# Will this change to a Trainium2 kernel pass its check?

The kernel runs 3 model parts in a row (tinystar, lstm, stablelm) on the 8 cores of one Trainium2 chip. It is written with Tile and Bass and kept as a source tree under src/, which a build step joins into one file. The check builds it, runs it in the instruction-level simulator with the race detector on, and compares the outputs with a reference. The source before the change passes.

## The change

~~~diff
--- a/src/duet.py
+++ b/src/duet.py
@@ -51,19 +51,17 @@
     def spread(self, g):
         return lambda s: self.decode.spread(s, g)
     def pieces(self):
-        low, high = (0, 1), (2, 3)
+        every = range(4)
         return (
-            (self.second_drive, self.pump(2), self.drive(1, low), self.turn(2)),
-            (self.drive(1, high), self.own_inputs, self.columns, self.pump(2), self.drive(2, low)),
-            (self.product(0), self.drive(2, (2,)), self.first_rows, self.pump(2), self.drive(2, (3,)),
-             self.turned_rows(0), self.turn(2), self.warm(4)),
-            (self.statistics, self.drive(3, range(4), (0,))),
-            (self.own_columns, self.qkv(0), self.drive(3, range(4), (1,)), self.turn(2)),
-            (self.turn(2), self.pump(4), self.qkv(1), self.turn(1), self.rotate, self.turn(1), self.warm(4)),
-            (self.product(1), self.queries, self.decode.prepare, self.pump(2), self.turn(4), self.scores(0), self.turned_rows(1),
-             self.scores(1), self.rows(0)),
-            (self.pump(4), self.product(2), self.rows(1), self.scores(2), self.weigh(0), self.weigh(1),
-             self.turned_rows(2), self.scores(3), self.rows(2, 3), self.spread(0), self.spread(1)),
+            (self.second_drive, self.pump(2), self.drive(1, every), self.turn(2)),
+            (self.drive(2, every), self.own_inputs, self.columns, self.pump(3), self.turn(2)),
+            (self.product(0), self.first_rows, self.pump(3), self.turned_rows(0), self.turn(2), self.warm(7)),
+            (self.statistics, self.pump(2), self.drive(3, every)),
+            (self.own_columns, self.pump(2), self.qkv(0), self.qkv(1), self.rotate),
+            (self.product(1), self.queries, self.decode.prepare, self.pump(4), self.scores(0), self.turned_rows(1)),
+            (self.scores(1), self.scores(2), self.rows(0, 1), self.weigh(0), self.weigh(1)),
+            (self.pump(4), self.product(2), self.scores(3), self.turned_rows(2), self.rows(2, 3), self.weigh(2), self.weigh(3), self.spread(0),
+             self.spread(1)),
         )
     def sends(self):
         ls, sl, gather = self.ls, self.sl, self.exchange.gather
@@ -79,9 +77,7 @@
             start.start_state(s, arena, c, ls)
             c.table(s, Act.Exp)
             load.small(s, self.ins, sl, self.vectors)
-            s.sp.wait(s.act, s.act.n)
-            self.stream.pump(s, 2)
-            self.keys.turn(s, 4)
+            self.keys.turn(s, 6)
         for n, (pieces, sends) in enumerate(zip(self.pieces(), self.sends())):
             steps.run(lanes, arena, c, ls, n, self.exchange, pieces, sends)
             if n == 3:
@@ -106,9 +102,6 @@
     def mix(self):
         d = self.decode
         with Section(self.lanes, "mix") as s:
-            self.stream.pump(s, len(self.stream.loads) - self.stream.sent)
-            d.weigh(s, 2)
-            d.weigh(s, 3)
             d.mix(s, 0)
             self.product(3)(s)
             d.new_weights(s, 0)
--- a/src/lstm/steps.py
+++ b/src/lstm/steps.py
@@ -1,4 +1,5 @@
 from src.common.order import Section
+from src.common.warm import warm
 from src.lstm import cell
 def run(lanes, arena, c, p, n, exchange, pieces, after):
     i, t = divmod(n, 2)
@@ -7,6 +8,8 @@
         if n == 0:
             state = p.h0t
             cell.back(s, arena, p, 0, 0, state)
+            warm(s, arena, 4, c.ident[:], p.w_back[:, 0, :], 8)
+            s.done(s.pe, c.ident)
             cell.drive(s, arena, c, p, 0, (0, 1, 2), (0,))
             first = most = s.pe.n
             cell.drive(s, arena, c, p, 0, (3,), (0,))
--- a/src/schedule.py
+++ b/src/schedule.py
@@ -32,7 +32,7 @@
     start = [c0.over(slots[6]), h0a.over(slots[0]), h0b.over(slots[1]), *rest]
     heads = [*(half.over(slots[0]) for half in w_q), *(half.over(slots[1]) for half in w_k)]
     w_v = [half.over(slots[6]) for half in w_v]
-    return [*first, *second[:3], *keys[:9], *second[3:], *values[:2], w_back, w_in, *keys[9:], *start, *heads[:2], *w_v, *heads[2:], *values[2:12], *w_o, *values[12:]]
+    return [*first, second[0], *keys[:4], *second[1:3], *keys[4:6], *second[3:], *values[:2], w_back, w_in, *keys[6:], *start, *heads[:2], *w_v, *heads[2:], *values[2:12], *w_o, *values[12:]]
 def run(tc, ins, outs):
     nc = tc.nc
     arena, lanes = Arena(nc), Lanes(tc, DMAS)
@@ -47,6 +47,6 @@
     buffers = [*(t[:] for t in (*ts.kvall, *ts.htx, ts.partx, *ls.xt, *ls.state, sl.x, *sl.mixall, *sl.y2all)), *outputs.buffers()]
     with Exchange(tc, SENDS, buffers) as exchange:
         hand_over = lambda s, ready: lstm_start.turned(s, arena, c, ls, ready)
-        tinystar.run(lanes, arena, c, ts, stream, exchange, ins, vectors, ls.y0, hand_over, lambda s: keys.turn(s, 14))
+        tinystar.run(lanes, arena, c, ts, stream, exchange, ins, vectors, ls.y0, hand_over, lambda s: keys.turn(s, 20))
         Duet(lanes, arena, c, ls, sl, keys, stream, exchange, ins, vectors).run(outputs)
 
--- a/src/stablelm/attend.py
+++ b/src/stablelm/attend.py
@@ -2,7 +2,7 @@
 from src.common.types import P, Act, Alu, Axis
 from src.stablelm.config import CHUNK, E, HEADS, OWN, PARTS, PER, SCALE
 from src.stablelm.heads import regroup
-SCORES, MIX = (4, 5, 0, 1), (2, 3, 4, 5)
+SCORES = MIX = (4, 5, 0, 1)
 class Decode:
     def __init__(self, nc, arena, c, p):
         self.nc, self.arena, self.c, self.p = nc, arena, c, p
@@ -120,8 +120,8 @@
         rows = slice(half * 64, half * 64 + 64)
         for g in (2 * half, 2 * half + 1):
             self.follow(s, s.pe, "taken", g)
-        s.claim(s.pe, half)
-        ps = self.arena.bank(half)[rows, 0:OWN]
+        s.claim(s.pe, 2 + half)
+        ps = self.arena.bank(2 + half)[rows, 0:OWN]
         for h in range(HEADS):
             last = nc.tensor.matmul(ps[:, h * E:(h + 1) * E], lhsT=p.m1[:, h, rows], rhs=p.stack[:], start=h == 0, stop=h == 3, skip_group_check=True)
         n = s.pe.mark(last)
@@ -138,7 +138,7 @@
         out = self.arena.bank16(7)[:, 0:P]
         n = moves.turn(s, self.c, out, [p.mixb[rows, u * P:(u + 1) * P] for u in range(2)], rows)
         s.give(7, s.dve, moves.copy_after(s, s.dve, p.mixt[half][:].rearrange("p u b -> p (u b)"), out, (s.pe, n)))
-        s.done(s.pe, p.m1, p.stack, p.mixb, self.c.ident, self.arena.pairs[0], self.arena.pairs[3])
+        s.done(s.pe, p.m1, p.stack, p.mixb, self.c.ident, self.arena.pairs[1], self.arena.pairs[3])
         s.hand(s.dve, p.mixt[half])
-        s.done(s.dve, p.mix32, p.mixb, p.stat, p.qkv, self.arena.pairs[0], self.arena.pairs[3])
+        s.done(s.dve, p.mix32, p.mixb, p.stat, p.qkv, self.arena.pairs[1], self.arena.pairs[3])
 
--- a/src/stablelm/heads.py
+++ b/src/stablelm/heads.py
@@ -44,6 +44,7 @@
     nc = s.lanes.nc
     x = p.qkv[:, 0:2 * OWN].rearrange("p (h t r) -> p h t r", h=2 * HEADS, r=ROT)[:, :, 0:2, :]
     a, b = (p.rot[:, i, :].rearrange("p (h t r) -> p h t r", t=2, r=ROT) for i in range(2))
+    s.claim(s.dve, "qkv")
     s.dve.wait_self()
     s.dve.mark(nc.vector.tensor_tensor(a, x, p.cs[:, 0:2, :].unsqueeze(1).to_broadcast([P, 2 * HEADS, 2, ROT]), Alu.mult))
     for t in range(2):
--- a/src/tinystar/layers.py
+++ b/src/tinystar/layers.py
@@ -7,12 +7,12 @@
         exchange.gather(p.kvall[l][:], p.kv[:])
         if l == 0:
             start.later(lanes, arena, c, p, ins, gap, vectors)
-        attend.run(lanes, arena, c, p, l, stream, (7, 10)[l])
+        attend.run(lanes, arena, c, p, l, stream, (9, 11)[l])
         if l == 0:
             start.second_vectors(lanes, arena, c, p)
             lanes.nc.gpsimd.memset(p.qt[E:E + 1, :, :], 0.0)
         if l == 0:
-            ffn.run(lanes, arena, c, p, l, stream, exchange, (5, 4, 2))
+            ffn.run(lanes, arena, c, p, l, stream, exchange, (0, 4, 2))
         else:
-            ffn.run(lanes, arena, c, p, l, stream, exchange, (3, 10, 0), y, tail, beside)
+            ffn.run(lanes, arena, c, p, l, stream, exchange, (0, 13, 0), y, tail, beside)
 
~~~

## Review

The diff adds s.claim(s.dve, "qkv") in src/stablelm/heads.py, moves bank claims in src/stablelm/attend.py and drops a wait in src/duet.py. Which lines of src define or use claim and give, and which of them use the key "qkv"?

~~~text
$ grep -rnE 'claim\(|give\(|def (done|hand|follow|wait_self|mark)|"qkv"' src
src/tinystar/project.py:35:        s.claim(s.pe, 2 + n)
src/tinystar/project.py:46:            s.give(2 + n, lane)
src/tinystar/attend.py:16:    def claim(self, *banks):
src/tinystar/attend.py:37:        self.claim(bank, *([bank + 1] if m > 1 else []))
src/tinystar/attend.py:58:        self.claim(3)
src/tinystar/attend.py:70:        self.claim(bank)
src/tinystar/attend.py:91:            self.claim(bank)
src/tinystar/attend.py:112:        self.claim(3)
src/common/norm.py:21:    s.claim(s.pe, bank)
src/common/warm.py:2:    s.claim(s.pe, bank)
src/common/stream.py:14:            s.give(t.name, s.pe)
src/common/stream.py:37:            s.claim(s.sp, *load.names)
src/common/order.py:4:    def mark(self, inst, by=1):
src/common/order.py:12:    def wait_self(self):
src/common/order.py:42:    def done(self, lane, *tensors):
src/common/order.py:45:    def hand(self, lane, *tensors, skip=0):
src/common/order.py:52:    def give(self, what, lane, n=None):
src/common/order.py:54:    def claim(self, lane, *what):
src/lstm/project.py:14:    s.claim(s.pe, bank)
src/lstm/project.py:23:    s.give(bank, s.dve)
src/lstm/project.py:24:    s.give("yt", s.dve, n)
src/lstm/project.py:29:    s.claim(s.pe, bank, "yt")
src/lstm/project.py:31:    s.give(bank, s.act, moves.copy_after(s, s.act, p.y1[i][:].rearrange("p t u -> p (t u)"), ps, (s.pe, n)))
src/lstm/project.py:37:    s.claim(s.pe, bank, "yt")
src/lstm/project.py:39:    s.give(bank, s.dve, moves.copy_after(s, s.dve, p.first[:], ps, (s.pe, n)))
src/lstm/cell.py:12:    s.claim(s.pe, ("gates", i % 2))
src/lstm/cell.py:32:    s.give(p.w_back.name, s.pe)
src/lstm/cell.py:49:    s.give(("gates", i % 2), s.act, out)
src/stablelm/attend.py:12:    def follow(self, s, lane, *key):
src/stablelm/attend.py:22:        s.claim(s.pe, bank)
src/stablelm/attend.py:25:            s.claim(s.pe, ("turned", keys.name))
src/stablelm/attend.py:35:            s.give(keys.name, s.pe)
src/stablelm/attend.py:60:        s.give(SCORES[g], s.act)
src/stablelm/attend.py:89:        s.claim(s.pe, bank)
src/stablelm/attend.py:109:            s.give(MIX[g], lane)
src/stablelm/attend.py:116:        s.claim(s.pe, 6)
src/stablelm/attend.py:117:        s.give(6, s.dve, regroup(s, self.p, self.arena.bank(6), self.p.stat[:, 5, :], self.p.stat[:, 6, :], half, rows))
src/stablelm/attend.py:123:        s.claim(s.pe, half)
src/stablelm/attend.py:130:        s.claim(s.dve, "qkv")
src/stablelm/attend.py:136:        s.claim(s.pe, 7)
(53 lines in all)
~~~

The list shows give and claim defined at src/common/order.py lines 52 and 54 and a "qkv" claim at src/stablelm/attend.py:130; 53 lines exist and the part beyond 40 was cut. What do claim, give, done and hand do in src/common/order.py, above all when a key is claimed twice or given twice?

~~~text
$ cat -n src/common/order.py | sed -n '1,75p'
1	class Lane:
2	    def __init__(self, engine, sem):
3	        self.engine, self.sem, self.n, self.seen = engine, sem, 0, {}
4	    def mark(self, inst, by=1):
5	        inst.then_inc(self.sem, by)
6	        self.n += by
7	        return self.n
8	    def wait(self, other, n):
9	        if n > self.seen.get(other, 0):
10	            self.engine.wait_ge(other.sem, n)
11	            self.seen[other] = n
12	    def wait_self(self):
13	        self.wait(self, self.n)
14	class Lanes:
15	    def __init__(self, tc, dmas):
16	        nc = tc.nc
17	        self.tc, self.nc = tc, nc
18	        self.spare = [tc.alloc_semaphore(f"dma{i}") for i in range(dmas)]
19	        self.pe = Lane(nc.tensor, tc.alloc_semaphore("lane_pe"))
20	        self.act = Lane(nc.scalar, tc.alloc_semaphore("lane_act"))
21	        self.dve = Lane(nc.vector, tc.alloc_semaphore("lane_dve"))
22	        self.pool = Lane(nc.gpsimd, tc.alloc_semaphore("lane_pool"))
23	        self.sp = Lane(nc.sync, None)
24	        self.dmas = []
25	    def dma(self):
26	        lane = Lane(None, self.spare.pop(0))
27	        self.dmas.append(lane)
28	        return lane
29	class Section:
30	    def __init__(self, lanes, name):
31	        self.lanes, self.name, self.keys, self.credits, self.arrivals = lanes, name, {}, {}, {}
32	        self.ends, self.hands, self.banks = {}, [], {}
33	        self.pe, self.act, self.dve, self.pool, self.sp = lanes.pe, lanes.act, lanes.dve, lanes.pool, lanes.sp
34	    def _all(self):
35	        return [self.pe, self.act, self.dve, self.pool, self.sp, *self.lanes.dmas]
36	    def __enter__(self):
37	        for lane in self._all():
38	            lane.n, lane.seen = 0, {}
39	        self.guard = self.lanes.tc.tile_critical(name=self.name, done=self.keys)
40	        self.guard.__enter__()
41	        return self
42	    def done(self, lane, *tensors):
43	        self.banks.update({(lane, t.name): (lane.n, t) for t in tensors if t.name.startswith("banks")})
44	        self.ends.setdefault(lane, {}).update((t.name, t) for t in tensors if not t.name.startswith("banks"))
45	    def hand(self, lane, *tensors, skip=0):
46	        self.hands.append((lane, lane.n + skip, tensors))
47	    def alone(self, c, lane, *tensors):
48	        self.hand(lane, *tensors)
49	        lane.mark(lane.engine.copy(c.spark[:], c.minus_half[:]) if lane is self.act else lane.engine.engine_nop())
50	    def early(self, lane, *tensors):
51	        lane.engine.clobber_nop([lane.engine.lower_ap(t[:]) for t in tensors])
52	    def give(self, what, lane, n=None):
53	        self.credits.setdefault(what, []).append((lane, lane.n if n is None else n))
54	    def claim(self, lane, *what):
55	        for one in what:
56	            for other, n in self.credits.pop(one, ()):
57	                lane.wait(other, n)
58	    def arrived(self, lane, tensor):
59	        for dma, n in self.arrivals.get(tensor.name, ()):
60	            lane.wait(dma, n)
61	    def load(self, lane, out, in_, *tensors, engine=None, run=None):
62	        cap = {"max_dma_last_dim": run} if run else {}
63	        n = lane.mark((engine or self.lanes.nc.sync).dma_start(out=out, in_=in_, **cap), 16)
64	        if tensors:
65	            self.done(lane, *tensors)
66	        return n
67	    def __exit__(self, *args):
68	        if args[0] is None:
69	            for (lane, _), (n, bank) in self.banks.items():
70	                self.keys.setdefault((lane.sem, n), []).append(bank[:])
71	            for lane, n, tensors in self.hands:
72	                self.keys.setdefault((lane.sem, min(n, lane.n)), []).extend(t[:] for t in tensors)
73	            for lane in self._all():
74	                if lane.n:
75	                    self.keys.setdefault((lane.sem, lane.n), []).extend(t[:] for t in self.ends.get(lane, {}).values())
~~~

Lines 52-58 show that claim pops the key's credits and waits on each, so an ungiven key waits on nothing; line 31 starts every section with empty credits. Following the diff's hunk, which engines write and read p.qkv in src/stablelm/heads.py, and who gives "qkv"?

~~~text
$ cat -n src/stablelm/heads.py | sed -n '1,75p'
1	from src.common import moves, norm
2	from src.common.types import P, Alu, Axis
3	from src.stablelm.config import BATCH, E, EPS, GROUPS, HEADS, KT, OWN, PER, ROT
4	def halves(p):
5	    x = p.x[:].rearrange("b r n -> b (r n)")
6	    return [x[:, h * 512:(h + 1) * 512] for h in range(2)]
7	def statistics(s, p):
8	    norm.stats(s, halves(p), p, EPS)
9	    s.hand(s.dve, p.x)
10	def turned(s, arena, c, p):
11	    ready = [norm.centre(s, p.xn[:, h * 512:(h + 1) * 512], x, p) for h, x in enumerate(halves(p))]
12	    s.done(s.dve, p.mv, p.rstd, p.xn, p.x)
13	    for h, lane in enumerate((s.dve, s.act)):
14	        n = norm.turn(s, c, 6 + h, arena.bank16(6 + h), [p.xn[:, k * P:(k + 1) * P] for k in range(4 * h, 4 * h + 4)], ready[h])
15	        lane.wait(s.pe, n)
16	        scaled(s, lane, arena, p, h)
17	    s.done(s.pe, p.xn, c.ident, arena.pairs[3])
18	def scaled(s, lane, arena, p, h):
19	    ps = arena.bank16(6 + h)
20	    for k in (*range(4 * h, 4 * h + 4), *range(8 + 4 * h, 12 + 4 * h)):
21	        i = k % 4
22	        norm.scale(s, lane, p.ht[:, k, :], ps[:, i * P:(i + 1) * P], p.vec[:, k:k + 1], p.vec[:, KT + k:KT + k + 1])
23	    s.give(6 + h, lane)
24	    s.give(("ht", h), lane)
25	    s.done(lane, p.ht, p.vec, arena.pairs[3])
26	def project(s, arena, c, p, n):
27	    nc = s.lanes.nc
28	    bank, cols = 6 + n % 2, slice(n * OWN, (n + 1) * OWN)
29	    s.claim(s.pe, bank)
30	    ps = arena.bank(bank)[:, 0:OWN]
31	    for h in range(2):
32	        s.claim(s.pe, ("ht", h))
33	        for k in (*range(4 * h, 4 * h + 4), *range(8 + 4 * h, 12 + 4 * h)):
34	            nc.tensor.matmul(ps, lhsT=p.ht[:, k, :], rhs=p.w[n][:, k, :], start=k == 0, stop=False)
35	    k = s.pe.mark(nc.tensor.matmul(ps, lhsT=c.ones[:, 0:P], rhs=p.bias[:, cols], start=False, stop=True))
36	    s.give(p.w[n].name, s.pe, k)
37	    lane = s.dve if n % 2 else s.act
38	    s.give(bank, lane, moves.copy_after(s, lane, p.qkv[:, cols], ps, (s.pe, k)))
39	    s.give("qkv", lane)
40	    s.hand(s.pe, p.ht)
41	    s.done(s.pe, p.w[n], p.bias, c.ones, arena.pairs[3])
42	    s.done(lane, p.qkv, arena.pairs[3])
43	def rotate(s, p):
44	    nc = s.lanes.nc
45	    x = p.qkv[:, 0:2 * OWN].rearrange("p (h t r) -> p h t r", h=2 * HEADS, r=ROT)[:, :, 0:2, :]
46	    a, b = (p.rot[:, i, :].rearrange("p (h t r) -> p h t r", t=2, r=ROT) for i in range(2))
47	    s.dve.wait_self()
48	    s.dve.mark(nc.vector.tensor_tensor(a, x, p.cs[:, 0:2, :].unsqueeze(1).to_broadcast([P, 2 * HEADS, 2, ROT]), Alu.mult))
49	    for t in range(2):
50	        one = p.cs[:, 2 + t:3 + t, :].to_broadcast([P, 2 * HEADS, ROT])
51	        s.dve.mark(nc.vector.tensor_tensor(b[:, :, t, :], x[:, :, 1 - t, :], one, Alu.mult))
52	    s.dve.wait_self()
53	    n = s.dve.mark(nc.vector.tensor_tensor(x, a, b, Alu.add))
54	    s.dve.wait_self()
55	    q, k = p.qkv[:, 0:OWN], p.qkv[:, OWN:2 * OWN]
56	    s.dve.mark(nc.vector.tensor_tensor(k, q, k, Alu.mult))
57	    s.dve.wait_self()
58	    s.dve.mark(nc.vector.tensor_reduce(p.stat[:, 7, :], k.rearrange("p (h e) -> p h e", e=E), axis=Axis.X, op=Alu.add))
59	    moves.copy_after(s, s.act, p.qd[:], q, (s.dve, n))
60	    s.done(s.dve, p.qkv, p.rot, p.cs, p.stat)
61	    s.done(s.act, p.qkv, p.qd)
62	def regroup(s, p, ps, values, out, picks, rows=slice(0, P)):
63	    nc, n = s.lanes.nc, rows.stop - rows.start
64	    spread = p.conv[:, picks, 0:n].rearrange("p (c j) -> p c j", j=PER)
65	    cols = n // PER
66	    first = rows.start // PER
67	    wide = values[:, first:first + cols].unsqueeze(2).to_broadcast([P, cols, PER])
68	    k = s.dve.mark(nc.vector.tensor_tensor(spread, wide, p.place[:].unsqueeze(1).to_broadcast([P, cols, PER]), Alu.mult))
69	    s.pe.wait(s.dve, k)
70	    k = s.pe.mark(nc.tensor.matmul(ps[rows, 0:GROUPS], lhsT=p.conv[:, picks, 0:n], rhs=p.quarter[:], start=True, stop=True))
71	    k = moves.copy_after(s, s.dve, out[rows], ps[rows, 0:GROUPS], (s.pe, k))
72	    s.done(s.pe, p.conv, p.quarter)
73	    s.done(s.dve, p.conv, p.place, p.stat)
74	    return k
75	def spread(s, arena, c, p, decode):
~~~

src/stablelm/heads.py lines 37-39 show even n copied to p.qkv by Act, odd n by DVE, each giving "qkv"; rotate at 47 waited on DVE itself, so the added claim supplies the Act wait if it shares their section. In src/duet.py, what do qkv, rotate, pump, warm, turn and the sections hold before the change?

~~~text
$ cat -n src/duet.py | sed -n '1,80p'
1	from src.common import norm
2	from src.common.order import Section
3	from src.common.types import Act
4	from src.common.warm import warm
5	from src.lstm import cell, project, start, steps
6	from src.stablelm import attend, heads, load, output
7	class Duet:
8	    def __init__(self, lanes, arena, c, ls, sl, keys, stream, exchange, ins, vectors):
9	        self.lanes, self.arena, self.c, self.ls, self.sl, self.stream, self.exchange = lanes, arena, c, ls, sl, stream, exchange
10	        self.keys, self.decode = keys, attend.Decode(lanes.nc, arena, c, sl)
11	        self.own, self.vectors, self.ins = lanes.dma(), vectors, ins
12	    def turn(self, n):
13	        return lambda s: self.keys.turn(s, n)
14	    def pump(self, n):
15	        return lambda s: self.stream.pump(s, n)
16	    def drive(self, i, quarters, step=(0, 1)):
17	        return lambda s: cell.drive(s, self.arena, self.c, self.ls, i, quarters, step)
18	    def second_drive(self, s):
19	        self.drive(0, range(4), (1,))(s)
20	    def columns(self, s):
21	        load.columns(s, self.arena, self.c, self.sl, 4)
22	    def warm(self, n):
23	        def piece(s):
24	            warm(s, self.arena, 5, self.c.ident[:], self.ls.w_back[:, 0, :], n)
25	            s.done(s.pe, self.c.ident)
26	        return piece
27	    def own_inputs(self, s):
28	        project.own_columns(s, self.c, self.ls, s.dve)
29	    def product(self, i):
30	        return lambda s: project.product(s, self.arena, self.c, self.ls, i, 7)
31	    def turned_rows(self, i):
32	        return lambda s: project.turned(s, self.arena, self.c, self.ls, i, 7)
33	    def first_rows(self, s):
34	        project.first_rows(s, self.arena, self.c, self.ls, 6)
35	    def statistics(self, s):
36	        heads.statistics(s, self.sl)
37	    def own_columns(self, s):
38	        load.own_input(s, self.c, self.sl, self.own)
39	    def qkv(self, part):
40	        return lambda s: heads.project(s, self.arena, self.c, self.sl, part)
41	    def rotate(self, s):
42	        heads.rotate(s, self.sl)
43	    def queries(self, s):
44	        heads.spread(s, self.arena, self.c, self.sl, self.decode)
45	    def scores(self, g):
46	        return lambda s: self.decode.scores(s, g)
47	    def rows(self, *groups):
48	        return lambda s: self.decode.rows(s, *groups)
49	    def weigh(self, g):
50	        return lambda s: self.decode.weigh(s, g)
51	    def spread(self, g):
52	        return lambda s: self.decode.spread(s, g)
53	    def pieces(self):
54	        low, high = (0, 1), (2, 3)
55	        return (
56	            (self.second_drive, self.pump(2), self.drive(1, low), self.turn(2)),
57	            (self.drive(1, high), self.own_inputs, self.columns, self.pump(2), self.drive(2, low)),
58	            (self.product(0), self.drive(2, (2,)), self.first_rows, self.pump(2), self.drive(2, (3,)),
59	             self.turned_rows(0), self.turn(2), self.warm(4)),
60	            (self.statistics, self.drive(3, range(4), (0,))),
61	            (self.own_columns, self.qkv(0), self.drive(3, range(4), (1,)), self.turn(2)),
62	            (self.turn(2), self.pump(4), self.qkv(1), self.turn(1), self.rotate, self.turn(1), self.warm(4)),
63	            (self.product(1), self.queries, self.decode.prepare, self.pump(2), self.turn(4), self.scores(0), self.turned_rows(1),
64	             self.scores(1), self.rows(0)),
65	            (self.pump(4), self.product(2), self.rows(1), self.scores(2), self.weigh(0), self.weigh(1),
66	             self.turned_rows(2), self.scores(3), self.rows(2, 3), self.spread(0), self.spread(1)),
67	        )
68	    def sends(self):
69	        ls, sl, gather = self.ls, self.sl, self.exchange.gather
70	        rows = lambda i: lambda: self.outputs.rows(self.exchange, ls, i)
71	        tokens, store = lambda: self.outputs.tokens(self.exchange, ls), self.outputs
72	        return ((), (tokens,), (lambda: gather(sl.x[:], ls.first[:]), store.store_tokens), (), (rows(0),), (),
73	                (rows(1), lambda: store.store_rows(0)), (rows(2),))
74	    def run(self, outputs):
75	        self.outputs = outputs
76	        lanes, arena, c, ls, sl = self.lanes, self.arena, self.c, self.ls, self.sl
77	        start.send_inputs(ls, self.exchange)
78	        with Section(lanes, "start_state") as s:
79	            start.start_state(s, arena, c, ls)
80	            c.table(s, Act.Exp)
~~~

Old pieces put qkv(0) and qkv(1) with rotate in different entries (lines 61-62); now they share one, so the claim orders DVE after Act's q copy. Open: banks 2, 3 in src/stablelm/attend.py, MIX sharing 4, 5, 0, 1, the lost Act wait, stream counts. What does run do at n == 3 and in mix, in src/duet.py?

~~~text
$ cat -n src/duet.py | sed -n '80,150p'
80	            c.table(s, Act.Exp)
81	            load.small(s, self.ins, sl, self.vectors)
82	            s.sp.wait(s.act, s.act.n)
83	            self.stream.pump(s, 2)
84	            self.keys.turn(s, 4)
85	        for n, (pieces, sends) in enumerate(zip(self.pieces(), self.sends())):
86	            steps.run(lanes, arena, c, ls, n, self.exchange, pieces, sends)
87	            if n == 3:
88	                norm.power(lanes, c, sl, self.exchange.cc.last_trigger)
89	                with Section(lanes, "centre") as s:
90	                    heads.turned(s, arena, c, sl)
91	        self.mix()
92	        outputs.rows(self.exchange, ls, 3)
93	        for half in range(2):
94	            self.exchange.gather(sl.mixall[half][:].rearrange("p r u b -> p r (u b)"), sl.mixt[half][:].rearrange("p u b -> p (u b)"))
95	        for i in range(1, 4):
96	            outputs.store_rows(i)
97	        with Section(lanes, "warm") as s:
98	            warm(s, arena, 0, self.c.ident[:], sl.w[2][:, 0:2, :], 5)
99	            s.done(s.pe, sl.w[2], self.c.ident)
100	        for half in range(2):
101	            output.run(lanes, arena, sl, half)
102	            rows = slice(half * 64, half * 64 + 64)
103	            self.exchange.to_first(sl.y2all[half][rows], sl.y2[half][rows], lambda r: sl.y2all[half][rows, r, :])
104	        for half in range(2):
105	            outputs.store_last(sl.y2all[half], half)
106	    def mix(self):
107	        d = self.decode
108	        with Section(self.lanes, "mix") as s:
109	            self.stream.pump(s, len(self.stream.loads) - self.stream.sent)
110	            d.weigh(s, 2)
111	            d.weigh(s, 3)
112	            d.mix(s, 0)
113	            self.product(3)(s)
114	            d.new_weights(s, 0)
115	            d.mix(s, 1)
116	            self.turned_rows(3)(s)
117	            d.spread(s, 2)
118	            d.take(s, 0)
119	            d.take(s, 1)
120	            self.qkv(2)(s)
121	            d.finish(s, 0)
122	            d.spread(s, 3)
123	            d.mix(s, 2)
124	            d.mix(s, 3)
125	            d.new_weights(s, 1)
126	            d.take(s, 2)
127	            d.take(s, 3)
128	            d.finish(s, 1)
129	            s.sp.wait(s.dve, s.dve.n)
~~~

Lines 106-128 of src/duet.py show the mix order: d.mix(0), product(3), new_weights, mix(1), spread(2), take, qkv(2), finish(0), later mix(2), mix(3); weigh(2), weigh(3) stood before d.mix(0), after the pump, and now move to entry 7. Which banks, credits and buffers do scores, weigh and spread in src/stablelm/attend.py use?

~~~text
$ cat -n src/stablelm/attend.py | sed -n '1,80p'
1	from src.common import moves
2	from src.common.types import P, Act, Alu, Axis
3	from src.stablelm.config import CHUNK, E, HEADS, OWN, PARTS, PER, SCALE
4	from src.stablelm.heads import regroup
5	SCORES, MIX = (4, 5, 0, 1), (2, 3, 4, 5)
6	class Decode:
7	    def __init__(self, nc, arena, c, p):
8	        self.nc, self.arena, self.c, self.p = nc, arena, c, p
9	        self.counts = {}
10	    def note(self, s, lane, *key):
11	        self.counts.setdefault((s, *key), []).append((lane, lane.n))
12	    def follow(self, s, lane, *key):
13	        for other, n in self.counts.get((s, *key), ()):
14	            lane.wait(other, n)
15	    def prepare(self, s):
16	        for px in self.p.px:
17	            s.dve.mark(self.nc.vector.memset(px[:], 0.0))
18	        self.note(s, s.dve, "cleared")
19	        s.done(s.dve, *self.p.px)
20	    def scores(self, s, g):
21	        nc, p, bank = self.nc, self.p, SCORES[g]
22	        s.claim(s.pe, bank)
23	        ps = self.arena.bank(bank)[:, 0:P].rearrange("p (h b) -> p h b", b=PER)
24	        for keys in p.keys[PARTS * g:PARTS * (g + 1)]:
25	            s.claim(s.pe, ("turned", keys.name))
26	        self.follow(s, s.pe, "queries")
27	        for b in range(g * PER, (g + 1) * PER):
28	            keys = p.keys[b // CHUNK]
29	            for t in range(2):
30	                last = nc.tensor.matmul(ps[:, :, b % PER], lhsT=keys[:, b % CHUNK, :, t], rhs=p.qx[:, t, :, b], start=b % PER + t == 0,
31	                                        stop=b % PER + t == PER, skip_group_check=True)
32	        s.pe.mark(last)
33	        self.note(s, s.pe, "scored", g)
34	        for keys in p.keys[PARTS * g:PARTS * (g + 1)]:
35	            s.give(keys.name, s.pe)
36	        s.done(s.pe, p.qx, self.arena.pairs[bank // 2], *p.keys[PARTS * g:PARTS * (g + 1)])
37	    def turned_scores(self, g):
38	        return self.arena.bank(SCORES[g])[:, P:2 * P]
39	    def rows(self, s, *groups):
40	        p, counts = self.p, []
41	        for g in groups:
42	            self.follow(s, s.act, "scored", g)
43	            counts.append(moves.copy(s, s.act, p.scores[:, g, :], self.arena.bank(SCORES[g])[:, 0:P]))
44	            s.done(s.act, p.scores, self.arena.pairs[SCORES[g] // 2])
45	        for g, n in zip(groups, counts):
46	            s.pe.wait(s.act, n)
47	            s.pe.mark(self.nc.tensor.transpose(self.turned_scores(g), p.scores[:, g, :], self.c.ident32[:]))
48	            self.note(s, s.pe, "rows", g)
49	            s.done(s.pe, p.scores, self.arena.pairs[SCORES[g] // 2], self.c.ident32)
50	    def weigh(self, s, g):
51	        nc, p, pair = self.nc, self.p, self.arena.pairs[SCORES[g] // 2]
52	        col = lambda i: p.stat[:, i, g:g + 1]
53	        self.follow(s, s.dve, "rows", g)
54	        s.dve.mark(nc.vector.reduce_max(col(1), self.turned_scores(g), axis=Axis.X))
55	        s.dve.wait_self()
56	        n = s.dve.mark(nc.vector.tensor_scalar(col(1), col(1), col(0), -SCALE, Alu.max, Alu.mult))
57	        s.act.wait(s.dve, n)
58	        s.act.mark(nc.scalar.activation(p.weights[:, g, :], self.turned_scores(g), Act.Exp, bias=col(1), scale=SCALE, accum_out=col(3)))
59	        s.act.mark(nc.scalar.activation(col(2), col(0), Act.Exp, bias=col(1), scale=SCALE))
60	        s.give(SCORES[g], s.act)
61	        self.note(s, s.act, "weighed", g)
62	        s.done(s.dve, p.stat, pair)
63	        s.done(s.act, p.stat, p.weights, pair)
64	    def spread(self, s, g):
65	        nc, p = self.nc, self.p
66	        col = lambda i: p.stat[:, i, g:g + 1]
67	        self.follow(s, s.dve, "weighed", g)
68	        s.dve.mark(nc.vector.tensor_tensor(col(4), col(3), col(2), Alu.add))
69	        s.dve.wait_self()
70	        s.dve.mark(nc.vector.reciprocal(col(4), col(4)))
71	        s.dve.wait_self()
72	        s.dve.mark(nc.vector.tensor_scalar(p.weights[:, g, :], p.weights[:, g, :], col(4), None, Alu.mult))
73	        s.dve.mark(nc.vector.tensor_tensor(col(5), col(2), col(4), Alu.mult))
74	        s.dve.wait_self()
75	        s.dve.mark(nc.vector.transpose(p.back[:, g, :], p.weights[:, g, :]))
76	        s.dve.wait_self()
77	        src = p.back[:, g, :].rearrange("p (r s b) -> p r s b", r=2, s=2)
78	        out = p.px[g][:].rearrange("p r (h s) b -> p h r s b", s=2)
79	        s.act.wait(s.dve, s.dve.n)
80	        self.follow(s, s.act, "cleared")
~~~

The mix order in src/duet.py left open which credits guard the banks that MIX names once it equals SCORES, and the banks of finish. Which claims, gives and done calls stand in lines 81-144 of src/stablelm/attend.py, where the diff changes finish?

~~~text
$ cat -n src/stablelm/attend.py | sed -n '81,144p'
81	        for h in range(HEADS):
82	            rows = slice(h * PER, (h + 1) * PER)
83	            moves.copy(s, s.dve if h < 2 else s.act, out[rows, h], src[rows])
84	        for lane in (s.act, s.dve):
85	            self.note(s, lane, "spread", g)
86	            s.done(lane, p.stat, p.weights, p.back, p.px[g])
87	    def mix(self, s, g):
88	        nc, p, bank = self.nc, self.p, MIX[g]
89	        s.claim(s.pe, bank)
90	        self.follow(s, s.pe, "spread", g)
91	        ps = self.arena.bank(bank)[:, 0:8 * PER]
92	        for b in range(g * PER, (g + 1) * PER):
93	            values, at = p.values[b // CHUNK], b % PER * 8
94	            s.arrived(s.pe, values)
95	            for pair in range(2):
96	                last = nc.tensor.matmul(ps[:, at:at + 8], lhsT=values[:, b % CHUNK, pair * P:(pair + 1) * P], rhs=p.px[g][:, pair, :, b % PER],
97	                                        start=at == 0 and pair == 0, stop=b % PER == PER - 1 and pair == 1, skip_group_check=True)
98	        s.pe.mark(last)
99	        self.note(s, s.pe, "mixed", g)
100	        s.done(s.pe, p.px[g], self.arena.pairs[bank // 2], *p.values[PARTS * g:PARTS * (g + 1)])
101	    def take(self, s, g):
102	        p, pair = self.p, self.arena.pairs[MIX[g] // 2]
103	        src = self.arena.bank(MIX[g])[:, 0:8 * PER].rearrange("p (b h s) -> p s h b", h=HEADS, s=2)
104	        for t, lane in enumerate((s.act, s.dve)):
105	            rows = slice(t * E, (t + 1) * E)
106	            self.follow(s, lane, "mixed", g)
107	            moves.copy(s, lane, p.m1[rows, :, g * PER:(g + 1) * PER], src[rows, t])
108	            self.note(s, lane, "taken", g)
109	            s.give(MIX[g], lane)
110	            s.done(lane, p.m1, pair)
111	    def new_weights(self, s, half):
112	        rows = slice(half * 64, half * 64 + 64)
113	        for g in (2 * half, 2 * half + 1):
114	            self.follow(s, s.dve, "spread", g)
115	        s.dve.wait_self()
116	        s.claim(s.pe, 6)
117	        s.give(6, s.dve, regroup(s, self.p, self.arena.bank(6), self.p.stat[:, 5, :], self.p.stat[:, 6, :], half, rows))
118	    def finish(self, s, half):
119	        nc, p = self.nc, self.p
120	        rows = slice(half * 64, half * 64 + 64)
121	        for g in (2 * half, 2 * half + 1):
122	            self.follow(s, s.pe, "taken", g)
123	        s.claim(s.pe, half)
124	        ps = self.arena.bank(half)[rows, 0:OWN]
125	        for h in range(HEADS):
126	            last = nc.tensor.matmul(ps[:, h * E:(h + 1) * E], lhsT=p.m1[:, h, rows], rhs=p.stack[:], start=h == 0, stop=h == 3, skip_group_check=True)
127	        n = s.pe.mark(last)
128	        heads = lambda t: t.rearrange("p (h e) -> p h e", e=E)
129	        new = heads(p.qkv[rows, 2 * OWN:])
130	        s.claim(s.dve, "qkv")
131	        s.dve.wait_self()
132	        s.dve.mark(nc.vector.tensor_tensor(heads(p.mix32[rows, :]), new, p.stat[rows, 6, :].unsqueeze(2).to_broadcast([64, HEADS, E]), Alu.mult))
133	        s.dve.wait_self()
134	        s.dve.wait(s.pe, n)
135	        n = s.dve.mark(nc.vector.tensor_tensor(p.mixb[rows, :], p.mix32[rows, :], ps, Alu.add))
136	        s.claim(s.pe, 7)
137	        s.pe.wait(s.dve, n)
138	        out = self.arena.bank16(7)[:, 0:P]
139	        n = moves.turn(s, self.c, out, [p.mixb[rows, u * P:(u + 1) * P] for u in range(2)], rows)
140	        s.give(7, s.dve, moves.copy_after(s, s.dve, p.mixt[half][:].rearrange("p u b -> p (u b)"), out, (s.pe, n)))
141	        s.done(s.pe, p.m1, p.stack, p.mixb, self.c.ident, self.arena.pairs[0], self.arena.pairs[3])
142	        s.hand(s.dve, p.mixt[half])
143	        s.done(s.dve, p.mix32, p.mixb, p.stat, p.qkv, self.arena.pairs[0], self.arena.pairs[3])
~~~

Lines 50-63, 87-117 and 123 show weigh giving SCORES[g] by Act, mix claiming MIX[g] and finish claiming bank half; lines 10-14 keep the notes per section. Open: stream order and counts after the pump of src/duet.py:109 is removed, and slots reused by heads over slots[0], slots[1]. What load order, slots and lifetimes does src/schedule.py set?

~~~text
$ cat -n src/schedule.py | sed -n '1,54p'
1	from src.common.arena import Arena
2	from src.common.consts import Consts
3	from src.common.exchange import Exchange
4	from src.common.order import Lanes
5	from src.common.stream import RING, Stream
6	from src.duet import Duet
7	from src.outputs import Outputs
8	from src.lstm import load as lstm_load
9	from src.lstm import start as lstm_start
10	from src.lstm.config import STEPS
11	from src.lstm.plan import Plan as LstmPlan
12	from src.stablelm import load as stablelm_load
13	from src.stablelm.keys import Keys
14	from src.stablelm.plan import Plan as StablelmPlan
15	from src.tinystar import layers as tinystar
16	from src.tinystar import load as tinystar_load
17	from src.tinystar.plan import Plan as TinystarPlan
18	SENDS = 2 + 2 * 2 + 2 + STEPS + 1 + 1 + STEPS // 2 + 2 + 2
19	DMAS = RING + 4
20	def all_loads(ins, c, ts, ls, sl):
21	    first, second = tinystar_load.loads(ins, ts, 0), tinystar_load.loads(ins, ts, 1)
22	    keys = stablelm_load.cache(sl.raw, ins["stablelm_k_past"])
23	    values = stablelm_load.cache(sl.values, ins["stablelm_v_past"])
24	    w_q, w_k, w_v, w_o = stablelm_load.weights(ins, sl)
25	    slots = ts.slots.tensors
26	    for i, load in enumerate(values[12:]):
27	        load.over(sl.keys[i])
28	    for i, slot in ((0, 5), (2, 2), (4, 3), (6, 4)):
29	        for load in values[i:i + 2]:
30	            load.over(slots[slot])
31	    w_back, w_in, h0a, h0b, c0, *rest = lstm_load.loads(ins, c, ls)
32	    start = [c0.over(slots[6]), h0a.over(slots[0]), h0b.over(slots[1]), *rest]
33	    heads = [*(half.over(slots[0]) for half in w_q), *(half.over(slots[1]) for half in w_k)]
34	    w_v = [half.over(slots[6]) for half in w_v]
35	    return [*first, *second[:3], *keys[:9], *second[3:], *values[:2], w_back, w_in, *keys[9:], *start, *heads[:2], *w_v, *heads[2:], *values[2:12], *w_o, *values[12:]]
36	def run(tc, ins, outs):
37	    nc = tc.nc
38	    arena, lanes = Arena(nc), Lanes(tc, DMAS)
39	    ts, ls, sl = TinystarPlan(arena), LstmPlan(arena), StablelmPlan(arena)
40	    stream = Stream(lanes)
41	    def first(s, c):
42	        tinystar_load.first(s, ins, c, ts, lanes.dma())
43	    c = Consts(lanes, arena, first)
44	    outputs = Outputs(nc, outs, c.pid)
45	    stream.add(all_loads(ins, c, ts, ls, sl))
46	    keys, vectors = Keys(sl), lanes.dma()
47	    buffers = [*(t[:] for t in (*ts.kvall, *ts.htx, ts.partx, *ls.xt, *ls.state, sl.x, *sl.mixall, *sl.y2all)), *outputs.buffers()]
48	    with Exchange(tc, SENDS, buffers) as exchange:
49	        hand_over = lambda s, ready: lstm_start.turned(s, arena, c, ls, ready)
50	        tinystar.run(lanes, arena, c, ts, stream, exchange, ins, vectors, ls.y0, hand_over, lambda s: keys.turn(s, 14))
51	        Duet(lanes, arena, c, ls, sl, keys, stream, exchange, ins, vectors).run(outputs)
~~~

The bank hunks in src/stablelm/attend.py rest on credits inside one section and on done across sections. The other open matter is the load stream: claim at src/common/stream.py:37 waits on given names. How does pump in that file bound its count and order a load after the slot's last reader?

~~~text
$ cat -n src/common/stream.py | sed -n '1,60p'
1	RING = 10
2	class Load:
3	    def __init__(self, tensor, *copies, run=None):
4	        self.tensor, self.copies, self.names, self.run = tensor, copies, [tensor.name], run
5	    def over(self, *tensors):
6	        self.names += [t.name for t in tensors]
7	        return self
8	class Slots:
9	    def __init__(self, tensors):
10	        self.tensors, self.put, self.got = tensors, 0, 0
11	    def free(self, s, *tensors):
12	        s.hand(s.pe, *tensors)
13	        for t in tensors:
14	            s.give(t.name, s.pe)
15	    def load(self, view):
16	        self.put += 1
17	        t = self.tensors[(self.put - 1) % len(self.tensors)]
18	        return Load(t, (t[:], view), run=1536)
19	    def halves(self, low, high):
20	        load = self.load(low)
21	        half = load.tensor.shape[0] // 2
22	        return Load(load.tensor, (load.tensor[0:half], low), (load.tensor[half:], high), run=1536)
23	    def take(self):
24	        self.got += 1
25	        return self.tensors[(self.got - 1) % len(self.tensors)]
26	class Stream:
27	    def __init__(self, lanes):
28	        self.lanes = lanes
29	        self.rings = [lanes.dma() for i in range(RING)]
30	        self.loads, self.sent = [], 0
31	    def add(self, loads):
32	        self.loads += loads
33	    def pump(self, s, n=1):
34	        for load in self.loads[self.sent:self.sent + n]:
35	            lane = self.rings[self.sent % RING]
36	            s.sp.wait(lane, lane.n)
37	            s.claim(s.sp, *load.names)
38	            for out, in_ in load.copies:
39	                s.load(lane, out, in_, run=load.run)
40	            s.hand(lane, load.tensor)
41	            s.arrivals.setdefault(load.tensor.name, []).append((lane, lane.n))
42	            self.sent += 1
~~~

Stream.pump claims load.names and records arrivals per section; project in src/stablelm/heads.py:26-42 has no arrived call, so a w half pumped in qkv's own section would be unordered. Open: load counts, slot frees, raw key buffers. Which lines of src pump, take or free slots, turn raw keys, or list loads?

~~~text
$ grep -rnE 'pump|slots\.|Slots\(|raw|def (turn|loads|weights|cache)\(|tail|beside|arrived\(|Load\(|return \[' src
src/duet.py:12:    def turn(self, n):
src/duet.py:14:    def pump(self, n):
src/duet.py:15:        return lambda s: self.stream.pump(s, n)
src/duet.py:56:            (self.second_drive, self.pump(2), self.drive(1, low), self.turn(2)),
src/duet.py:57:            (self.drive(1, high), self.own_inputs, self.columns, self.pump(2), self.drive(2, low)),
src/duet.py:58:            (self.product(0), self.drive(2, (2,)), self.first_rows, self.pump(2), self.drive(2, (3,)),
src/duet.py:62:            (self.turn(2), self.pump(4), self.qkv(1), self.turn(1), self.rotate, self.turn(1), self.warm(4)),
src/duet.py:63:            (self.product(1), self.queries, self.decode.prepare, self.pump(2), self.turn(4), self.scores(0), self.turned_rows(1),
src/duet.py:65:            (self.pump(4), self.product(2), self.rows(1), self.scores(2), self.weigh(0), self.weigh(1),
src/duet.py:83:            self.stream.pump(s, 2)
src/duet.py:109:            self.stream.pump(s, len(self.stream.loads) - self.stream.sent)
src/outputs.py:10:        return [self.y0[:, :, :], *(t[:, :, :] for t in self.y1)]
src/tinystar/layers.py:3:def run(lanes, arena, c, p, stream, exchange, ins, vectors, y, tail, beside):
src/tinystar/layers.py:17:            ffn.run(lanes, arena, c, p, l, stream, exchange, (3, 10, 0), y, tail, beside)
src/tinystar/start.py:35:        stream.pump(s, 2)
src/tinystar/project.py:60:        w = p.slots.take()
src/tinystar/project.py:63:        p.slots.free(s, w)
src/tinystar/project.py:66:        stream.pump(s, loads)
src/tinystar/plan.py:46:        self.slots = Slots([ring.take(f"ts_w{i}", [P, 6, D], BF16) for i in range(7)])
src/tinystar/ffn.py:12:        s.arrived(s.pe, weights[k // 6])
src/tinystar/ffn.py:52:            p.slots.free(s, weights[g - 1])
src/tinystar/ffn.py:65:def run(lanes, arena, c, p, l, stream, exchange, loads, y=None, tail=None, beside=None):
src/tinystar/ffn.py:69:        w_o = p.slots.take()
src/tinystar/ffn.py:72:        p.slots.free(s, w_o)
src/tinystar/ffn.py:73:        stream.pump(s, loads[0])
src/tinystar/ffn.py:76:    ups, downs = ([p.slots.take() for _ in range(BLOCKS)] for _ in range(2))
src/tinystar/ffn.py:87:        if beside:
src/tinystar/ffn.py:88:            beside(s)
src/tinystar/ffn.py:99:        stream.pump(s, loads[1])
src/tinystar/ffn.py:107:        if tail:
src/tinystar/ffn.py:108:            tail(s, sums)
src/tinystar/ffn.py:111:        p.slots.free(s, *downs)
src/tinystar/ffn.py:113:        stream.pump(s, loads[2])
src/tinystar/attend.py:66:    def turn(self, g, unit):
src/tinystar/attend.py:133:        stream.pump(s, loads)
src/tinystar/load.py:10:    return Load(p.wkv[l], (p.wkv[l][:, :, 0:E], view("tinystar_w_k")), (p.wkv[l][:, :, E:P], view("tinystar_w_v")))
src/tinystar/load.py:51:    loads = [p.slots.load(view("tinystar_w_q")), p.slots.halves(w_o[0], w_o[1])]
src/tinystar/load.py:52:    return loads + [p.slots.load(up[:, :, b * D:(b + 1) * D]) for b in range(BLOCKS)] + [p.slots.load(down[b]) for b in range(BLOCKS)]
src/tinystar/load.py:53:def loads(ins, p, l):
src/tinystar/load.py:54:    return [key_value_weights(ins, p, l), *blocks(ins, p, l)]
(74 lines in all)
~~~

The list shows pump sites at src/tinystar/start.py:35, project.py:66, attend.py:133, ffn.py:73, 99, 113, with slots freed at project.py:63 and ffn.py:52, 72, 111; 74 lines exist, so the load lists stay partly open. In src/lstm/steps.py, where are the pieces emitted against the gates reads, for drive(2, every), drive(3, every) and the new warm?

~~~text
$ cat -n src/lstm/steps.py | sed -n '1,60p'
1	from src.common.order import Section
2	from src.lstm import cell
3	def run(lanes, arena, c, p, n, exchange, pieces, after):
4	    i, t = divmod(n, 2)
5	    with Section(lanes, f"step{n}") as s:
6	        s.early(s.pe, arena.pairs[i % 2])
7	        if n == 0:
8	            state = p.h0t
9	            cell.back(s, arena, p, 0, 0, state)
10	            cell.drive(s, arena, c, p, 0, (0, 1, 2), (0,))
11	            first = most = s.pe.n
12	            cell.drive(s, arena, c, p, 0, (3,), (0,))
13	            ready = s.pe.n
14	            s.done(s.pe, state)
15	        else:
16	            state = p.state[(n - 1) // 2]
17	            first, most, ready = cell.back(s, arena, p, i, t, state[:, (n - 1) % 2])
18	            s.hand(s.pe, state)
19	        cell.advance(s, arena, p, i, t, most, ready)
20	        s.sp.wait(s.pe, first)
21	        for piece in pieces:
22	            piece(s)
23	    exchange.gather(p.state[i][:, t], p.send[t][:])
24	    for piece in after:
25	        piece()
~~~

Lines 19-22 of src/lstm/steps.py emit advance before all pieces, so the claim of ("gates", i % 2) by a drive among the pieces comes after that section's advance; step 0 also calls drive at lines 10 and 12, before advance. Still open: with the pump of src/duet.py:109 gone, do the fixed counts reach the whole list, and which raw buffers and list lengths do the loads use?

~~~text
$ grep -rnE 'Load\(|raw\b|w_o\b|stream, [0-9(]|project\.run|BLOCKS =|BLOCKS,|return .*\[.* for |def (loads|weights|turn)\(' src
src/main.py:4:    spec = {"stablelm_" + name: (None, EIGHT) for name in ("w_q", "w_k", "w_v", "w_o")}
src/duet.py:12:    def turn(self, n):
src/outputs.py:10:        return [self.y0[:, :, :], *(t[:, :, :] for t in self.y1)]
src/tinystar/layers.py:6:        project.run(lanes, arena, c, p, l, stream, (1, 0)[l])
src/tinystar/layers.py:10:        attend.run(lanes, arena, c, p, l, stream, (7, 10)[l])
src/tinystar/config.py:5:BLOCKS = UT // KT
src/tinystar/ffn.py:5:from src.tinystar.config import B_M, B_UP, BLOCKS, D, EPS, G_M, KT, PARTS, UT
src/tinystar/ffn.py:69:        w_o = p.slots.take()
src/tinystar/ffn.py:70:        residual(s, arena, p, [own(s, arena, c, p, l, p.mix, [w_o], 0, h) for h in range(2)])
src/tinystar/ffn.py:71:        statistics(s, arena, c, p, w_o[:, 0, 0:512])
src/tinystar/ffn.py:72:        p.slots.free(s, w_o)
src/tinystar/attend.py:66:    def turn(self, g, unit):
src/tinystar/load.py:4:from src.tinystar.config import B_A, B_KV, B_M, B_Q, B_UP, BLOCKS, D, E, G_A, G_M, HEADS, KT, SCALE
src/tinystar/load.py:10:    return Load(p.wkv[l], (p.wkv[l][:, :, 0:E], view("tinystar_w_k")), (p.wkv[l][:, :, E:P], view("tinystar_w_v")))
src/tinystar/load.py:50:    w_o = ins["tinystar_w_o"][l, :, :].rearrange("(u k e) n -> u e k n", u=2, e=E)
src/tinystar/load.py:51:    loads = [p.slots.load(view("tinystar_w_q")), p.slots.halves(w_o[0], w_o[1])]
src/tinystar/load.py:52:    return loads + [p.slots.load(up[:, :, b * D:(b + 1) * D]) for b in range(BLOCKS)] + [p.slots.load(down[b]) for b in range(BLOCKS)]
src/tinystar/load.py:53:def loads(ins, p, l):
src/schedule.py:22:    keys = stablelm_load.cache(sl.raw, ins["stablelm_k_past"])
src/schedule.py:24:    w_q, w_k, w_v, w_o = stablelm_load.weights(ins, sl)
src/schedule.py:35:    return [*first, *second[:3], *keys[:9], *second[3:], *values[:2], w_back, w_in, *keys[9:], *start, *heads[:2], *w_v, *heads[2:], *values[2:12], *w_o, *values[12:]]
src/common/norm.py:20:def turn(s, c, bank, ps, tiles, ready):
src/common/moves.py:2:def turn(s, c, out, tiles, rows=slice(0, P)):
src/common/arena.py:8:    "raw": (80 * KB + 47616, 16 * KB),
src/common/stream.py:18:        return Load(t, (t[:], view), run=1536)
src/common/stream.py:22:        return Load(load.tensor, (load.tensor[0:half], low), (load.tensor[half:], high), run=1536)
src/lstm/plan.py:28:        raw = arena.region("raw")
src/lstm/plan.py:29:        self.w_in = raw.take("ls_w_in", [P, KT, 4 * P], BF16)
src/lstm/plan.py:30:        self.w_back = raw.take("ls_w_back", [P, KT, 4 * P], BF16)
src/lstm/load.py:7:    return Load(w, *((w[:, :, q * P:(q + 1) * P], view[:, q, bass.ds(pid, 1), :, :].rearrange("p c k u -> p (c k) u")) for q in range(4)))
src/lstm/load.py:10:def loads(ins, c, p):
src/lstm/load.py:12:    b_in = Load(p.b_in, *((p.b_in[:, q * P:(q + 1) * P], bias[:, q, bass.ds(c.pid, 1), :].rearrange("o c u -> o (c u)")) for q in range(4)))
src/lstm/load.py:15:    w_own = own(c.pid, ins["lstm_w_o"].rearrange("(k p) (c u) -> p c k u", p=P, c=8)).rearrange("p c k u -> p (c k) u")
src/lstm/load.py:16:    h0 = [Load(t, (t[:], ins["lstm_h0"][:, i * HID // 2:(i + 1) * HID // 2])) for i, t in enumerate(p.h0)]
src/lstm/load.py:17:    return [gate_columns(c.pid, p.w_back, ins["lstm_w_back"]), gate_columns(c.pid, p.w_in, ins["lstm_w_in"]), *h0, Load(p.c0, (p.c0[:], c0)),
src/lstm/load.py:18:            Load(p.b_row, (p.b_row[:], b_row)), b_in, Load(p.w_own, (p.w_own[:], w_own))]
src/build.py:152:        return [x.decode() for x in lines]
src/stablelm/output.py:11:            last = nc.tensor.matmul(ps, lhsT=p.mixall[half][:, k // 2, k % 2, :], rhs=p.w_o[:, k, :], start=k == 0, stop=k == KT - 1)
src/stablelm/output.py:15:        s.done(s.pe, p.w_o, p.mixall[half], arena.pairs[1])
src/stablelm/plan.py:4:VALUES = (("ring", 45 * KB), ("ring", 18 * KB), ("ring", 27 * KB), ("ring", 36 * KB), ("raw", 0), ("ring", 0), ("keys", 0), ("keys", 8 * KB))
(51 lines in all)
~~~

src/lstm/plan.py:28-30 puts w_in and w_back in region raw, where src/stablelm/plan.py:4 also puts one values group; src/tinystar/layers.py:6 pumps 1 and 0, and src/lstm/load.py:17-18 fixes the start list. The number of w_o loads and the place of the raw keys were not shown. Do the counts and the moved reads hold when the check runs?

## Verdict

1. The change regroups pieces, reorders loads and moves banks. 2. In src/stablelm/heads.py:37-39 Act copies q and DVE copies k into p.qkv; section boundaries ordered Act's q before rotate. Now they share step 4; the added claim pops both "qkv" credits, so DVE waits for Act. 3. project has no arrived. Pumps 2+1+9+0+4+2+0+11+0+13 reach 42 loads before the steps, then 44, 47, 50, 52, 54, 58, 62. With two BLOCKS and two w_o loads (both likely), w_k is loads 45-46, sent in step 1, before step 4; 62 then ends the list. 4. One values group shares region raw with w_in; by that count it is loads 53-54, sent in step 4, after drive(3) in step 3. 5. src/lstm/steps.py:19-22 emits advance before the pieces, so drive's claim likely finds Act's gates credit (give at src/lstm/cell.py:49). 6. weigh(2), weigh(3) follow rows in step 7; spread(2), spread(3) find no note in mix and rest on done for stat and weights (src/stablelm/attend.py:62-63), likely enough. 7. mix and finish use banks 4, 5, 0, 1 and 2, 3; pairs are declared, finish with pairs[1]. 8. Open: the place of the raw keys sent earlier, and the dropped Act wait, whose pump went with it. The heaviest risk, step 2 of this trace, is closed; the change likely passes.

Forecast: passes.

## The check

~~~text
tile_stack_tinystar_lstm_stablelm.py: 35 modules, 1678 lines
Relative error of output 0 in the simulator: 4.581e-03
Relative error of output 1 in the simulator: 4.905e-03
Relative error of output 2 in the simulator: 5.984e-03
1 passed
~~~

## What the pass rests on

The check passed, so the load counts and moved readers held, while the place of the raw keys stays unread. Sharing one section between qkv(0) and rotate rests on the added claim in src/stablelm/heads.py. Does the check fail once that one line is taken away, and with which message?

In step 4 Act copies the q columns of bank 6 into p.qkv, while DVE copies the k columns and then rotates q and k in place. The claim of "qkv" pops the credits given by project and makes DVE wait for Act's count. Without it the waits of DVE in rotate are on its own count, and the k copy ahead of them waits for PE's second product, not for Act. The read of q, and the write over it, are then unordered with Act's write of q.

~~~diff
--- a/src/stablelm/heads.py
+++ b/src/stablelm/heads.py
@@ -44,7 +44,6 @@
     nc = s.lanes.nc
     x = p.qkv[:, 0:2 * OWN].rearrange("p (h t r) -> p h t r", h=2 * HEADS, r=ROT)[:, :, 0:2, :]
     a, b = (p.rot[:, i, :].rearrange("p (h t r) -> p h t r", t=2, r=ROT) for i in range(2))
-    s.claim(s.dve, "qkv")
     s.dve.wait_self()
     s.dve.mark(nc.vector.tensor_tensor(a, x, p.cs[:, 0:2, :].unsqueeze(1).to_broadcast([P, 2 * HEADS, 2, ROT]), Alu.mult))
     for t in range(2):
~~~

The build likely succeeds, and the race detector likely stops the run with a RaceCondition on the qkv tensor between Act's copy of the q columns and DVE's first multiplication in rotate.

~~~text
tile_stack_tinystar_lstm_stablelm.py: 35 modules, 1677 lines
E   concourse.bass_interp.WorkerRaceCondition: Worker process crashed during simulation: 1 (exit code 1), 2 (exit code 1), 3 (exit code 1), 4 (exit code 1), 5 (exit code 1), 6 (exit code 1), 7 (exit code 1), 8 (exit code 1)
E   Worker 1 raised bass_rust.RaceCondition: Single-core race (core 0)
E   READ(timed_kernel/sl_qkv_241) without proper synchronization with prior op WRITE(timed_kernel/sl_qkv_241) which is Activation instruction #187, but this READ is only synchronized with Activation instructions through #186.
E   Prior Instruction I-3555 : ACT TensorCopy wait:S[Pool_88]>=10 out=[dt.float32@timed_kernel/sl_qkv_241_set:[[768, 128], [1, 256]]] in=[dt.float32@banks67_set:[[1024, 128], [1, 256]]]  update:S[lane_act]++1 layer=timed_kernel
E   Current Instruction I-3576 : DVE TensorTensor wait:S[lane_dve]>=228 out=[dt.float32@timed_kernel/sl_rot_242_set:[[256, 128], [1, 128]]] in=[dt.float32@timed_kernel/sl_qkv_241_set:[[768, 128], [64, 8], [1, 16]], dt.float32@timed_kernel/sl_cs_178_set:[[32, 128], [0, 8], [1, 16]]] op=AluOpType.mult  update:S[lane_dve]++1 layer=timed_kernel
E   Prior WRITE AP: PhysicalAccessPattern(ap=[[768, 128], [1, 256]], offset=0, dtype=dt.float32, dynamic_ap_info=None, memref='timed_kernel/sl_qkv_241', memsetref='timed_kernel/sl_qkv_241_set', shape_register=None, bass_ap=None)
E   Current READ AP: PhysicalAccessPattern(ap=[[768, 128], [64, 8], [1, 16]], offset=0, dtype=dt.float32, dynamic_ap_info=None, memref='timed_kernel/sl_qkv_241', memsetref='timed_kernel/sl_qkv_241_set', shape_register=None, bass_ap=None)
E   Shadow view of prior WRITE:1269
E   Shadow view of current READ:1280
E   Prior Instruction Traceback:
E     File "test_sim_stack_tinystar_lstm_stablelm.py", line 1161, in test_tile_stack_tinystar_lstm_stablelm
E       _rtest()
E     File "test_sim_stack_tinystar_lstm_stablelm.py", line 867, in test_tile_stack_tinystar_lstm_stablelm
E       _ret = tile_stack_tinystar_lstm_stablelm_kernel(tc, ins, outs)
E     File "src/main.py:10, in tile_stack_tinystar_lstm_stablelm_kernel
E       schedule__run(tc, ins, outs)
E     File "src/schedule.py:51, in schedule__run
E       duet__Duet(lanes, arena, c, ls, sl, keys, stream, exchange, ins, vectors).run(outputs)
E     File "src/duet.py:82, in run
E       lstm_steps__run(lanes, arena, c, ls, n, self.exchange, pieces, sends)
E     File "src/lstm/steps.py:25, in lstm_steps__run
E       piece(s)
E     File "src/duet.py:40, in <lambda>
E       return lambda s: stablelm_heads__project(s, self.arena, self.c, self.sl, part)
E     File "src/stablelm/heads.py:38, in stablelm_heads__project
E       s.give(bank, lane, common_moves__copy_after(s, lane, p.qkv[:, cols], ps, (s.pe, k)))
E     File "src/common/moves.py:15, in common_moves__copy_after
E       return common_moves__copy(s, lane, out, in_)
E     File "src/common/moves.py:11, in common_moves__copy
E       return lane.mark((nc.scalar.copy if lane is s.act else nc.vector.tensor_copy)(out, in_))
E   Current Instruction Traceback:
E     File "test_sim_stack_tinystar_lstm_stablelm.py", line 1161, in test_tile_stack_tinystar_lstm_stablelm
E       _rtest()
E     File "test_sim_stack_tinystar_lstm_stablelm.py", line 867, in test_tile_stack_tinystar_lstm_stablelm
E       _ret = tile_stack_tinystar_lstm_stablelm_kernel(tc, ins, outs)
E     File "src/main.py:10, in tile_stack_tinystar_lstm_stablelm_kernel
E       schedule__run(tc, ins, outs)
E     File "src/schedule.py:51, in schedule__run
E       duet__Duet(lanes, arena, c, ls, sl, keys, stream, exchange, ins, vectors).run(outputs)
E     File "src/duet.py:82, in run
...
E     File "src/stablelm/heads.py:48, in stablelm_heads__rotate
E       s.dve.mark(nc.vector.tensor_tensor(a, x, p.cs[:, 0:2, :].unsqueeze(1).to_broadcast([common_types__P, 2 * stablelm_config__HEADS, 2, stablelm_config__ROT]), common_types__Alu.mult))
E   caused by RuntimeError: in instruction I-3576: OpDebugInfo(OpDebugInfoData { op_name: None, tensorizer_id: None, filename: Some("tile_stack_tinystar_lstm_stablelm.py"), lineno: Some(536), bass_funcname: Some("stablelm_heads__rotate"), kernel_name: Some("test_tile_stack_tinystar_lstm_stablelm:timed_kernel"), 
E   (The other workers' errors are in this exception's `raised`, and on stderr.)
1 failed
~~~

## Why

The change puts qkv(0), qkv(1) and rotate into one section, step 4. In src/stablelm/heads.py, project has Act copy the q columns into p.qkv and DVE the k columns, each giving "qkv"; the claim added to rotate makes DVE wait for Act's count on lane_act. With that claim the check passed. With that line alone removed, the race detector stopped the run with a RaceCondition on sl_qkv: DVE's first multiplication read it while synchronized with Act only through #186, the copy being #187. The runs do not isolate the load counts, the bank moves or the dropped Act wait. Here, Act's q copy and DVE's rotate held in separate sections without the claim and in one section with it, and failed in one section without it.

Read before the verdict: src/common/order.py:1-75, src/stablelm/heads.py:1-75, src/duet.py:1-80, src/duet.py:80-150, src/stablelm/attend.py:1-80, src/stablelm/attend.py:81-144, src/schedule.py:1-54, src/common/stream.py:1-60, src/lstm/steps.py:1-60.
